# Will this change to a Trainium2 kernel pass its check?

The kernel runs 3 model parts in a row (falcon3, mt5d, qwen306) on the 8 cores of one Trainium2 chip. It is written with Tile and Bass and kept as a source tree under src/, which a build step joins into one file. The check builds it, runs it in the instruction-level simulator with the race detector on, and compares the outputs with a reference. The source before the change passes.

## The change

~~~diff
--- a/src/common/exchange.py
+++ b/src/common/exchange.py
@@ -26,6 +26,25 @@
         return self.send(dst, src, late, repeat=pattern)
     def scatter(self, dst, src, pattern):
         self.send(dst, src, False, rearrange=pattern)
+    def relay(self, dst, slot, src):
+        near, far, passed = (self.free.pop(0) for _ in range(3))
+        for arm in self.tc.SwitchCoreId([mybir.EngineType.Pool], n=ARMS):
+            rank = arm.logical % 8
+            partner, half = rank ^ 4, [rank - rank % 4 + i for i in range(4)]
+            def put(who, r, sem, src):
+                target = core_of(arm, r)
+                self.cc.remote_dma(slot(who), src, remote_sem=sem, pid=target.pnc, routing_id=target.rid, dma_engine_mask=route(arm, rank, r))
+            def arrives(sem, sources, what, **how):
+                self.cc.wait_inc(sem, sum(route(arm, r, rank).bit_count() for r in sources), acquire=[what], **how)
+            put(rank, partner, far, src)
+            for r in half:
+                put(rank, r, near, src)
+            arrives(far, [partner], slot(partner), block_collective=True)
+            for r in half:
+                if r != rank:
+                    put(partner, r, passed, slot(partner))
+            arrives(near, half, dst)
+            arrives(passed, [r for r in half if r != rank], dst)
     def to_first(self, dst, slot, src):
         sem = self.free.pop(0)
         for arm in self.tc.SwitchCoreId([mybir.EngineType.Pool], n=ARMS):
@@ -34,20 +53,6 @@
                                dma_engine_mask=route(arm, rank, 0))
             if rank == 0:
                 self.cc.wait_inc(sem, sum(route(arm, r, 0).bit_count() for r in range(8)), acquire=[dst])
-    def probe(self, k, dst, src, outs):
-        sems = [self.free.pop(0) for _ in range(8)]
-        for arm in self.tc.SwitchCoreId([mybir.EngineType.Pool], n=ARMS):
-            rank, target = arm.logical % 8, core_of(arm, 0)
-            self.cc.remote_dma(dst[rank][:], src, remote_sem=sems[rank], pid=target.pnc, routing_id=target.rid,
-                               dma_engine_mask=route(arm, rank, 0))
-            if rank == 0:
-                for r in range(8):
-                    self.cc.wait_inc(sems[r], route(arm, r, 0).bit_count(), acquire=[dst[r][:]])
-    def log(self, k, dst, outs):
-        for r in range(1, 8):
-            k.nc.gpsimd.tensor_copy(outs[0][:], dst[r][:])
-        for r in range(7, 0, -1):
-            k.nc.scalar.copy(outs[1][:], dst[r][:])
     def close(self):
         self.block.__exit__(None, None, None)
 
--- a/src/mt5d/load.py
+++ b/src/mt5d/load.py
@@ -19,6 +19,8 @@
     for n in names:
         paired(k, "w" + n, "w_" + n, 3)
 def third(k):
+    plain(k, "wo", "w_o", 3)
+    paired(k, "wcq", "w_cq", 3)
     plain(k, "wco", "w_co", 3)
     paired(k, "gate", "w_gate")
     paired(k, "up", "w_up")
--- a/src/mt5d/memory.py
+++ b/src/mt5d/memory.py
@@ -19,32 +19,29 @@
             mm = k.pe.matmul(b[:, 160 * m:160 * m + 160], p.wck[:, j, 128 * m:128 * m + 128], p.memT[:, j, :],
                              start=m == 0 and j == 0, stop=j == 5, skip_group_check=True)
     k.V.wait(k.P.up(mm))
-    k.V.up(k.dve.tensor_copy(p.ck[:], b[:, 0:480].rearrange("p (m n) -> p m n", m=3)))
+    k.V.up(k.dve.tensor_copy(p.ckv[:, 0:480], b[:, 0:480]))
 def project_values(k):
     p = k.m
     k.P.wait(*p.w_in["wcv"])
-    for t, n, dst, bank in ((0, 128, p.cv, 7), (1, 32, p.cv2, 5)):
+    for t, n, dst, bank in ((0, 128, p.ckv[:, 480:864], 7), (1, 32, p.cv2[:], 5)):
         b = k.bank[bank]
         for j in range(6):
             mm = k.pe.matmul(b[0:n, 0:384], p.memT[:, j, 128 * t:128 * t + n], p.wcv[:, j, :], start=j == 0, stop=j == 5)
         k.A.wait(k.P.up(mm))
-        k.A.up(k.act.copy(dst[:], b[0:n, 0:384]))
-def send_keys(k):
+        k.A.up(k.act.copy(dst, b[0:n, 0:384]))
+def send(k):
     p = k.m
-    k.x.gather(p.ck_all[:], p.ck[:].rearrange("p m n -> p (m n)"), "R p f -> S p R f")
-def send_values(k):
-    p = k.m
-    k.x.gather(p.cv_all[:], p.cv[:], "R p f -> S p R f")
+    k.x.relay(p.ckv_all[:], lambda r: p.ckv_all[:, r, :], p.ckv[:])
     for u in range(2):
         k.x.gather(p.cv_tail[u][:], p.cv2[16 * u:16 * u + 16, :], "R p f -> S (R p) f")
 def keys(k, h, lo, hi):
     m, i = h // 2, h % 2
     a, j = m // 3, m % 3
-    return k.m.ck_all[64 * i:64 * i + 64, 4 * a:4 * a + 4, 160 * j + lo:160 * j + hi]
+    return k.m.ckv_all[64 * i:64 * i + 64, 4 * a:4 * a + 4, 160 * j + lo:160 * j + hi]
 def values(k, h):
     a, j = h // 6, h % 6
     dims = slice(64 * j, 64 * j + 64)
-    whole = [(k.m.cv_all[:, 4 * a + t, dims], slice(128), t) for t in range(4)]
+    whole = [(k.m.ckv_all[:, 4 * a + t, 480 + 64 * j:544 + 64 * j], slice(128), t) for t in range(4)]
     rows = slice(64 * a, 64 * a + 64)
     return whole + [(k.m.cv_tail[u][rows, dims], rows, 4 + (u ^ a)) for u in range(2)]
 
--- a/src/mt5d/plan.py
+++ b/src/mt5d/plan.py
@@ -9,12 +9,10 @@
         self.memT = D.take("m_memT", [128, 6, 160], BF16, (F_FRONT, M_QKV))
         self.wcv = D.take("m_wcv", [128, 6, 384], BF16, (F_FFN, M_QKV))
         X = a.region("X")
-        self.ck = X.take("m_ck", [128, 3, 160], BF16, (F_ATT, M_SELF))
-        self.cv = X.take("m_cv", [128, 384], BF16, (M_QKV, M_SELF))
+        self.ckv = X.take("m_ckv", [128, 864], BF16, (F_ATT, M_SELF))
         self.cv2 = X.take("m_cv2", [32, 384], BF16, (M_QKV, M_SELF))
-        self.ck_all = a.region("D").take("m_ck_all", [128, 8, 480], BF16, (M_QKV, M_CROSS))
         C = a.region("C")
-        self.cv_all = C.take("m_cv_all", [128, 8, 384], BF16, (M_SELF, M_CROSS))
+        self.ckv_all = C.take("m_ckv_all", [128, 8, 864], BF16, (M_SELF, M_CROSS))
         self.cv_tail = [C.take(f"m_cv_tail{u}", [128, 384], BF16, (M_SELF, M_CROSS)) for u in range(2)]
         A = a.region("A")
         for n, last in (("wq", M_QKV), ("wk", M_QKV), ("wv", M_QKV), ("wo", M_MID), ("wcq", M_MID)):
--- a/src/mt5d/qkv.py
+++ b/src/mt5d/qkv.py
@@ -1,6 +1,5 @@
 from src.common.kernel import ALU
 from src.common.products import columns, plain
-from src.mt5d import memory
 def begin(k, y0):
     p = k.m
     src = k.f.y0T[:, 0:6, :]
@@ -35,7 +34,6 @@
     p = k.m
     k.x.gather(p.k_all[:], p.k[:].rearrange("p i n -> p (i n)"), "R p f -> S p R f")
     last = [k.x.gather(p.v_all[u][:], p.v[5 * u::10, :], "R p f -> S (R p) f", late=u == 1) for u in range(2)][1]
-    memory.send_keys(k)
     k.x.arrive(last, block=True)
 def query(k, name, bank, factor=None, sums=None):
     p = k.m
--- a/src/qwen306/plan.py
+++ b/src/qwen306/plan.py
@@ -7,7 +7,7 @@
         self.v_past = B.take("q_v_past", [128, 16, 4, 128], BF16, (F_FFN2 + 1, Q_ATT))
         self.k_rows = B.take("q_k_rows", [128, 16, 4, 128], BF16, (F_FFN2 + 1, Q_QKV))
         self.kT = a.region("C", 16).take("q_kT", [128, 16, 512], BF16, (M_SELF, Q_ATT))
-        self.gate = a.region("C", 8).take("q_gate", [128, 8, 384], BF16, (M_SELF, Q_FFN))
+        self.gate = a.region("D").take("q_gate", [128, 8, 384], BF16, (M_SELF, Q_FFN))
         self.up = a.region("D", 7.5).take("q_up", [128, 8, 384], BF16, (M_SELF, Q_FFN))
         self.sum1 = a.region("X").take("q_sum1", [128, 8, 128], BF16, (M_CO, Q_OUT))
         self.sum2 = a.region("B0", 29.5).take("q_sum2", [128, 8, 128], BF16, (M_CO, Q_OUT))
--- a/src/schedule.py
+++ b/src/schedule.py
@@ -1,4 +1,3 @@
-from concourse import mybir
 from src.common.consts import Consts
 from src.common.exchange import Exchange
 from src.common.kernel import Kernel
@@ -65,21 +64,16 @@
         for group in (2, 3):
             load.gate_up(k, group)
         load.down(k)
-        m_load.first(k, "kv")
+        m_load.first(k, "k")
         ffn.finish(k, lambda: tables(k, SILU))
         down.first(k)
         down.product(k, (4, 5))
-        k.G.wait(p.down_in[7])
-        k.G.up(k.pool.memset(k.probe_src[:], 0.0))
-    k.x.probe(k, k.probe[1], k.probe_src[:], k.probe_out)
     down.send(k, 0)
-    k.x.log(k, k.probe[1], k.probe_out)
 def mt5d(k):
     p = k.m
     with Section(k):
         k.w.hold_sent(k.f.part[0])
-        m_load.first(k, "q")
-        m_load.plain(k, "wo", "w_o", 3)
+        m_load.first(k, "vq")
         p.h0_zero = k.G.up(k.pool.memset(p.h0[:], 0.0))
         down.product(k, range(6, 13))
     with Section(k):
@@ -94,12 +88,11 @@
     qkv.send(k)
     with Section(k):
         k.w.hold_sent(p.k)
-        m_load.paired(k, "wcq", "w_cq", 3)
         m_load.third(k)
         memory.project_values(k)
         qkv.query(k, "wq", 4, factor)
         warm(k, 3, 6)
-    memory.send_values(k)
+    memory.send(k)
     with Section(k):
         q_load.keys(k, 0, 4)
         m_attention.first(k)
@@ -185,14 +178,8 @@
     m.norm = Columns(k, m_config.TILES, m_config.COLS, m_config.DIM, m.sq, m.hg, m.r)
     q.norm = Columns(k, q_config.TILES, q_config.SEQ, q_config.DIM, q.sq, q.hg, q.r)
     k.turner = cache.Turner(k)
-    R = k.arena.region("K", 6.25)
-    sb = lambda name: R.take(name, [128, 16], mybir.dt.bfloat16, (0, 20))
-    k.probe = [[sb(f"probe{i}_{r}") for r in range(8)] for i in range(2)]
-    k.probe_src, k.probe_out = sb("probe_src"), (sb("probe_out"), sb("probe_out1"))
-    for t in (*k.probe[0], *k.probe[1], k.probe_src):
-        k.nc.gpsimd.memset(t[:], 0.0)
-    into = (*[t for i in range(2) for t in k.probe[i]], *f.mix_all, *f.x1_all, f.ssq_all, f.x1_own, *f.part_in, m.k_all, *m.v_all, m.ck_all, m.cv_all, *m.cv_tail, m.h_all, m.part_in, m.next_in, q.sum1, q.sum2)
-    k.x = Exchange(k, 31, [t[:] for t in into] + [t[:, :] for t in (k.y0_all, k.y1_all)])
+    into = (*f.mix_all, *f.x1_all, f.ssq_all, f.x1_own, *f.part_in, m.k_all, *m.v_all, m.ckv_all, *m.cv_tail, m.h_all, m.part_in, m.next_in, q.sum1, q.sum2)
+    k.x = Exchange(k, 24, [t[:] for t in into] + [t[:, :] for t in (k.y0_all, k.y1_all)])
     with tc.manual_schedule():
         falcon3(k)
         mt5d(k)
~~~

## Review

The change replaces two gathers by a relay in src/common/exchange.py. How does the exchange allocate semaphores, send, and wait for arrival?

~~~text
$ cat -n src/common/exchange.py | sed -n '1,75p'
1	from concourse import mybir
2	from concourse.libnrt import ArmIdentity, get_dma_mask_from_physical
3	ARMS = 128
4	def core_of(arm, rank):
5	    first = int(arm) - int(arm) % 8
6	    chip = [ArmIdentity(first + q, n=ARMS) for q in range(8)]
7	    return next(a.pa for a in chip if a.logical % 8 == rank)
8	def route(arm, source, target):
9	    return get_dma_mask_from_physical(core_of(arm, source).phys, core_of(arm, target).phys)
10	class Exchange:
11	    def __init__(self, k, sems, shared):
12	        self.tc = k.tc
13	        self.block = k.tc.collective(replica_groups=[list(range(8))], sems=sems, shared_outs=shared)
14	        self.cc = self.block.__enter__()
15	        self.free = list(self.cc.sems)
16	    def send(self, dst, src, late, **pattern):
17	        sem = self.free.pop(0)
18	        arrival = sem, self.cc.remote_dma_broadcast_einops(dst, src, remote_sem=sem, **pattern), dst
19	        if late:
20	            return arrival
21	        self.arrive(arrival)
22	    def arrive(self, arrival, block=False):
23	        sem, inc, dst = arrival
24	        self.cc.wait_inc(sem, inc, acquire=[dst], block_collective=block)
25	    def gather(self, dst, src, pattern, late=False):
26	        return self.send(dst, src, late, repeat=pattern)
27	    def scatter(self, dst, src, pattern):
28	        self.send(dst, src, False, rearrange=pattern)
29	    def to_first(self, dst, slot, src):
30	        sem = self.free.pop(0)
31	        for arm in self.tc.SwitchCoreId([mybir.EngineType.Pool], n=ARMS):
32	            rank, target = arm.logical % 8, core_of(arm, 0)
33	            self.cc.remote_dma(slot(rank), src, remote_sem=sem, pid=target.pnc, routing_id=target.rid,
34	                               dma_engine_mask=route(arm, rank, 0))
35	            if rank == 0:
36	                self.cc.wait_inc(sem, sum(route(arm, r, 0).bit_count() for r in range(8)), acquire=[dst])
37	    def probe(self, k, dst, src, outs):
38	        sems = [self.free.pop(0) for _ in range(8)]
39	        for arm in self.tc.SwitchCoreId([mybir.EngineType.Pool], n=ARMS):
40	            rank, target = arm.logical % 8, core_of(arm, 0)
41	            self.cc.remote_dma(dst[rank][:], src, remote_sem=sems[rank], pid=target.pnc, routing_id=target.rid,
42	                               dma_engine_mask=route(arm, rank, 0))
43	            if rank == 0:
44	                for r in range(8):
45	                    self.cc.wait_inc(sems[r], route(arm, r, 0).bit_count(), acquire=[dst[r][:]])
46	    def log(self, k, dst, outs):
47	        for r in range(1, 8):
48	            k.nc.gpsimd.tensor_copy(outs[0][:], dst[r][:])
49	        for r in range(7, 0, -1):
50	            k.nc.scalar.copy(outs[1][:], dst[r][:])
51	    def close(self):
52	        self.block.__exit__(None, None, None)
~~~

The exchange pops one semaphore per send from a fixed list (lines 15 and 17), and probe pops 8 (line 38). What order does src/schedule.py give the Mt5d sections and sends, and what do the third load and memory sends stand between?

~~~text
$ cat -n src/schedule.py | sed -n '81,160p'
81	        m_load.first(k, "q")
82	        m_load.plain(k, "wo", "w_o", 3)
83	        p.h0_zero = k.G.up(k.pool.memset(p.h0[:], 0.0))
84	        down.product(k, range(6, 13))
85	    with Section(k):
86	        tables(k, LN_EXP)
87	        qkv.begin(k, reduce.add_up(k, 0, 4, k.V))
88	        qkv.mask(k)
89	        down.product(k, (13,))
90	        factor = p.norm.factors(k.bank[5])
91	        down.product(k, (14, 15))
92	    with Section(k):
93	        qkv.keys_values(k, factor)
94	    qkv.send(k)
95	    with Section(k):
96	        k.w.hold_sent(p.k)
97	        m_load.paired(k, "wcq", "w_cq", 3)
98	        m_load.third(k)
99	        memory.project_values(k)
100	        qkv.query(k, "wq", 4, factor)
101	        warm(k, 3, 6)
102	    memory.send_values(k)
103	    with Section(k):
104	        q_load.keys(k, 0, 4)
105	        m_attention.first(k)
106	    with Section(k):
107	        m_attention.second(k)
108	        out.add_to_x(k, "wo", 7)
109	        p.norm.begin(p.x[:], "mt5d_g_c", p.x_in, p.h)
110	        warm(k, 2, 3)
111	        qkv.query(k, "wcq", 1, sums=0)
112	    with Section(k):
113	        cross.first(k)
114	    with Section(k):
115	        cross.second(k)
116	        out.add_to_x(k, "wco", 4)
117	        p.norm.begin(p.x[:], "mt5d_g_m", p.x_in)
118	        p.norm.scaled(k.bank[2], p.hn[:], (3, 3))
119	    k.x.gather(p.h_all[:], p.hn[:].rearrange("p i n -> p (i n)"), "R p f -> S p R f")
120	    down.send(k, 1)
121	    with Section(k):
122	        tables(k, GELU)
123	        k.w.hold_sent(p.hn)
124	        q_load.keys(k, 4, 8)
125	        q_load.front(k)
126	        q_load.values(k, 0, 6)
127	        k.turner.run(k, 7, (5, 6, 7))
128	    with Section(k):
129	        m_ffn.run(k)
130	    m_ffn.send(k)
131	def qwen306(k):
132	    p = k.q
133	    with Section(k):
134	        tables(k, LN_EXP)
135	        k.pool.memset(p.qrow[:], 0.0)
136	        k.pool.memset(p.sum2[:], 0.0)
137	        p.zeroed = k.G.up(k.pool.memset(p.qpad[:], 0.0))
138	        warm(k, 5, 2)
139	        reduce.add_up(k, 1, 6, k.A)
140	        k.turner.run(k, 9, (0, 1, 2, 3, 7))
141	        reduce.rows(k, (5, 6))
142	    reduce.send(k)
143	    with Section(k):
144	        k.w.hold_sent(k.m.part)
145	        q_load.values(k, 6, 8)
146	        q_load.rest(k)
147	        q_qkv.take_x(k, 4)
148	        warm(k, 7, 4)
149	        q_qkv.turn(k, *q_qkv.project(k, 5))
150	        warm(k, 7, 5)
151	        full, s2 = q_attention.scores(k)
152	        done = q_attention.rows(k, full, s2)
153	        warm(k, 5, 7)
154	        q_attention.mixed(k, done)
155	        q_ffn.parts(k, p.wo, p.mix, 2, 2, p.part[0], p.mix_in, p.w_in["wo"])
156	    q_ffn.send(k, p.sum1, p.part[0])
157	    k.is_first = k.sp.partition_id() == 0
158	    reduce.store(k)
159	    with Section(k):
160	        m_reduce.run(k, (3, 4))
~~~

Lines 95 to 102 place the third load and value sends after qkv.send. Hazards to trace are: semaphore total with 24, byte sharing in regions D, C and X, relay waits that meet other cores' increments, load order, and engine blocking. The schedule lines showed where tiles are used, but not how regions are placed. Where do regions and takes stand in src/?

~~~text
$ grep -rnE 'region\(|def take|F_FRONT|M_SELF *=|range\(2[0-9]\)' src
src/schedule.py:188:    R = k.arena.region("K", 6.25)
src/qwen306/plan.py:6:        B = a.region("B1")
src/qwen306/plan.py:9:        self.kT = a.region("C", 16).take("q_kT", [128, 16, 512], BF16, (M_SELF, Q_ATT))
src/qwen306/plan.py:10:        self.gate = a.region("C", 8).take("q_gate", [128, 8, 384], BF16, (M_SELF, Q_FFN))
src/qwen306/plan.py:11:        self.up = a.region("D", 7.5).take("q_up", [128, 8, 384], BF16, (M_SELF, Q_FFN))
src/qwen306/plan.py:12:        self.sum1 = a.region("X").take("q_sum1", [128, 8, 128], BF16, (M_CO, Q_OUT))
src/qwen306/plan.py:13:        self.sum2 = a.region("B0", 29.5).take("q_sum2", [128, 8, 128], BF16, (M_CO, Q_OUT))
src/qwen306/plan.py:14:        A = a.region("A")
src/qwen306/plan.py:21:        E = a.region("E", 0, 8)
src/qwen306/plan.py:45:        S = a.region("S", 8, 5)
src/qwen306/qkv.py:4:def take_x(k, bank):
src/common/stages.py:1:F_FRONT, F_ATT, F_WO, F_WO2, F_FFN, F_FFN2, F_DOWN, F_DOWN2 = range(8)
src/common/arena.py:29:    def region(self, name, at=0.0, size=None):
src/common/arena.py:38:    def take(self, name, shape, dtype, live):
src/common/consts.py:4:from src.common.stages import END, F_FRONT
src/common/consts.py:6:LIFE = (F_FRONT, END)
src/common/consts.py:18:        region = k.arena.region("K")
src/mt5d/plan.py:2:from src.common.stages import F_ATT, F_DOWN2, F_FFN, F_FFN2, F_FRONT, M_CO, M_CROSS, M_FFN, M_MID, M_OUT, M_QKV, M_SELF, Q_ATT, Q_QKV
src/mt5d/plan.py:6:        D = a.region("D")
src/mt5d/plan.py:7:        self.mem = D.take("m_mem", [128, 2, 768], BF16, (F_FRONT, F_ATT))
src/mt5d/plan.py:8:        self.wck = D.take("m_wck", [128, 6, 384], BF16, (F_FRONT, F_ATT))
src/mt5d/plan.py:9:        self.memT = D.take("m_memT", [128, 6, 160], BF16, (F_FRONT, M_QKV))
src/mt5d/plan.py:11:        X = a.region("X")
src/mt5d/plan.py:15:        self.ck_all = a.region("D").take("m_ck_all", [128, 8, 480], BF16, (M_QKV, M_CROSS))
src/mt5d/plan.py:16:        C = a.region("C")
src/mt5d/plan.py:19:        A = a.region("A")
src/mt5d/plan.py:22:        B = a.region("B0")
src/mt5d/plan.py:32:        S = a.region("S", 4, 4)
src/mt5d/plan.py:43:        S = a.region("S", 13, 8)
src/mt5d/plan.py:49:        S = a.region("S", 13, 8)
src/mt5d/plan.py:51:        over_k = a.region("B0", 18)
src/mt5d/plan.py:53:        self.hn = a.region("E", 8, 1).take("m_hn", [128, 6, 24], BF16, (M_CO, M_FFN))
src/mt5d/plan.py:54:        O = a.region("B0", 0, 9)
src/falcon3/plan.py:2:from src.common.stages import F_ATT, F_DOWN, F_FFN, F_FFN2, F_FRONT, F_WO, F_WO2, M_MID, M_OUT, M_QKV, M_SELF, Q_QKV
src/falcon3/plan.py:3:EARLY = (F_FRONT, F_FRONT)
src/falcon3/plan.py:8:        A = a.region("A")
src/falcon3/plan.py:12:        self.wo = A.take("f_wo", [128, 16, 256], BF16, (F_FRONT, F_WO2))
src/falcon3/plan.py:13:        B = a.region("B0"), a.region("B1")
src/falcon3/plan.py:14:        self.gate, self.up = ([r.take(f"f_{n}{g}", [128, 4, 1024], BF16, (F_FRONT, F_FFN)) for g in range(4)] for r, n in zip(B, ("gate", "up")))
src/falcon3/plan.py:15:        self.down = a.region("C").take("f_down", [128, 8, 2048], BF16, (F_FRONT, M_QKV))
(57 lines in all)
~~~

The list showed f_down in region C with a life through M_QKV, and qwen306 tiles placed in C, D, X and B0 next to the Mt5d tiles. How does src/common/arena.py place tiles, and does it refuse or merely share overlapping lives?

~~~text
$ cat -n src/common/arena.py | sed -n '1,80p'
1	from concourse import mybir
2	KIB = 1024
3	REGIONS = {"K": 7, "A": 48, "B0": 32, "B1": 32, "C": 32, "D": 15, "E": 18, "S": 21, "X": 2.5}
4	F32, BF16 = mybir.dt.float32, mybir.dt.bfloat16
5	SIZE = {F32: 4, BF16: 2}
6	def row_bytes(shape, dtype):
7	    size = SIZE[dtype]
8	    for n in shape[1:]:
9	        size *= n
10	    return size
11	class Arena:
12	    def __init__(self, nc):
13	        self.nc, self.total = nc, int(sum(REGIONS.values()) * KIB)
14	        self.base = -(-nc._sbuf_addr_for_side(None) // 32) * 32
15	        self.slab = nc.alloc_sbuf_tensor("slab", [128, self.total], mybir.dt.uint8)
16	        self.taken, self.constants = [], set()
17	        self.bank = [nc.alloc_psum_tensor(f"bank{i}", [128, 512], F32) for i in range(8)]
18	        self.tensors = {b.name: b for b in self.bank}
19	    def place(self, name, shape, dtype, at, live):
20	        end = at + row_bytes(shape, dtype)
21	        assert at % 32 == 0 and end <= self.total, (name, at, end)
22	        for other, lo, hi, span in self.taken:
23	            apart = at >= hi or end <= lo or live[0] > span[1] or span[0] > live[1]
24	            assert apart, f"{name} {at}..{end} {live} meets {other} {lo}..{hi} {span}"
25	        self.taken.append((name, at, end, live))
26	        t = self.nc.alloc_sbuf_tensor_at(name, list(shape), dtype, offset=self.base + at)
27	        self.tensors[t.name] = t
28	        return t
29	    def region(self, name, at=0.0, size=None):
30	        names = list(REGIONS)
31	        start = int(sum(REGIONS[n] for n in names[:names.index(name)]) * KIB)
32	        end = start + int(REGIONS[name] * KIB)
33	        at = start + int(at * KIB)
34	        return Region(self, at, end if size is None else at + int(size * KIB))
35	class Region:
36	    def __init__(self, arena, at, end):
37	        self.arena, self.at, self.end = arena, at, end
38	    def take(self, name, shape, dtype, live):
39	        t = self.arena.place(name, shape, dtype, self.at, live)
40	        self.at += -(-row_bytes(shape, dtype) // 32) * 32
41	        assert self.at <= self.end, f"{name}: region over by {self.at - self.end}"
42	        return t
~~~

The arena lines show that the lives of tiles that share bytes must not overlap. By row bytes, ckv_all takes 8x864x2 = 13824 and the two tails 2x384x2 = 1536, 15360 in all, below q_kT at 16384 of C. The placement of q_gate at D takes 8x384x2 = 6144 bytes, below q_up at 7680, over m_mem and m_wck that end at F_ATT. The earlier lines left open what the collective does with acquired tiles and block_collective. Where are remote_dma, wait_inc and block_collective defined in lib/concourse?

~~~text
$ grep -rnE 'block_collective|def wait_inc|def remote_dma|shared_outs' lib/concourse
(library or docs, not printed)
~~~

The exchange lines showed each send taking one semaphore from the list. What is the complete list of sends in src/, to count the semaphores against 24, and where are the renamed tiles used?

~~~text
$ grep -rnE 'k\.x\.|\bx\.(gather|scatter|to_first)|ck_all|cv_all|\.cv\b|\.ck\b|probe|send_keys|send_values' src
src/schedule.py:73:        k.G.up(k.pool.memset(k.probe_src[:], 0.0))
src/schedule.py:74:    k.x.probe(k, k.probe[1], k.probe_src[:], k.probe_out)
src/schedule.py:76:    k.x.log(k, k.probe[1], k.probe_out)
src/schedule.py:102:    memory.send_values(k)
src/schedule.py:119:    k.x.gather(p.h_all[:], p.hn[:].rearrange("p i n -> p (i n)"), "R p f -> S p R f")
src/schedule.py:174:    k.x.to_first(p.sum2[:], lambda r: p.sum2[:, r, :], p.part[1][:])
src/schedule.py:190:    k.probe = [[sb(f"probe{i}_{r}") for r in range(8)] for i in range(2)]
src/schedule.py:191:    k.probe_src, k.probe_out = sb("probe_src"), (sb("probe_out"), sb("probe_out1"))
src/schedule.py:192:    for t in (*k.probe[0], *k.probe[1], k.probe_src):
src/schedule.py:194:    into = (*[t for i in range(2) for t in k.probe[i]], *f.mix_all, *f.x1_all, f.ssq_all, f.x1_own, *f.part_in, m.k_all, *m.v_all, m.ck_all, m.cv_all, *m.cv_tail, m.h_all, m.part_in, m.next_in, q.sum1, q.sum2)
src/schedule.py:200:    k.x.close()
src/qwen306/ffn.py:10:    k.x.gather(dst[:], src[:], "R p f -> S p R f")
src/common/exchange.py:37:    def probe(self, k, dst, src, outs):
src/mt5d/reduce.py:17:    k.x.to_first(k.y1_all[:, :], lambda r: k.y1_all[24 * r:24 * r + 24, :], k.m.y1r[:])
src/mt5d/plan.py:12:        self.ck = X.take("m_ck", [128, 3, 160], BF16, (F_ATT, M_SELF))
src/mt5d/plan.py:13:        self.cv = X.take("m_cv", [128, 384], BF16, (M_QKV, M_SELF))
src/mt5d/plan.py:15:        self.ck_all = a.region("D").take("m_ck_all", [128, 8, 480], BF16, (M_QKV, M_CROSS))
src/mt5d/plan.py:17:        self.cv_all = C.take("m_cv_all", [128, 8, 384], BF16, (M_SELF, M_CROSS))
src/mt5d/memory.py:22:    k.V.up(k.dve.tensor_copy(p.ck[:], b[:, 0:480].rearrange("p (m n) -> p m n", m=3)))
src/mt5d/memory.py:26:    for t, n, dst, bank in ((0, 128, p.cv, 7), (1, 32, p.cv2, 5)):
src/mt5d/memory.py:32:def send_keys(k):
src/mt5d/memory.py:34:    k.x.gather(p.ck_all[:], p.ck[:].rearrange("p m n -> p (m n)"), "R p f -> S p R f")
src/mt5d/memory.py:35:def send_values(k):
src/mt5d/memory.py:37:    k.x.gather(p.cv_all[:], p.cv[:], "R p f -> S p R f")
src/mt5d/memory.py:39:        k.x.gather(p.cv_tail[u][:], p.cv2[16 * u:16 * u + 16, :], "R p f -> S (R p) f")
src/mt5d/memory.py:43:    return k.m.ck_all[64 * i:64 * i + 64, 4 * a:4 * a + 4, 160 * j + lo:160 * j + hi]
src/mt5d/memory.py:47:    whole = [(k.m.cv_all[:, 4 * a + t, dims], slice(128), t) for t in range(4)]
src/mt5d/ffn.py:38:    k.x.gather(p.next_in[:], p.next[:].rearrange("p i n -> p (i n)"), "R p f -> S p R f")
src/mt5d/ffn.py:39:    k.x.scatter(p.part_in[:], p.part[:].rearrange("p s i n -> p s (i n)"), "R p S f -> S p R f")
src/mt5d/qkv.py:36:    k.x.gather(p.k_all[:], p.k[:].rearrange("p i n -> p (i n)"), "R p f -> S p R f")
src/mt5d/qkv.py:37:    last = [k.x.gather(p.v_all[u][:], p.v[5 * u::10, :], "R p f -> S (R p) f", late=u == 1) for u in range(2)][1]
src/mt5d/qkv.py:38:    memory.send_keys(k)
src/mt5d/qkv.py:39:    k.x.arrive(last, block=True)
src/falcon3/down.py:34:    k.x.scatter(k.f.part_in[i][:], k.f.part[i][:], "R p S f -> S p R f")
src/falcon3/reduce.py:24:    k.x.to_first(k.y0_all[:, :], lambda r: k.y0_all[32 * r:32 * r + 32, :], k.f.y0r[:])
src/falcon3/attention.py:51:    k.x.gather(k.f.mix_all[t][:], k.f.mix[t][:], "R p f -> S p R f")
src/falcon3/wo.py:39:    k.x.gather(k.f.x1_all[t][:], k.f.x1g[t][:], "R p f -> S p R f")
src/falcon3/wo.py:41:    k.x.gather(k.f.ssq_all[:], k.f.ssq[:], "R p f -> S (R p) f")
src/falcon3/wo.py:43:    k.x.scatter(k.f.x1_own[:], k.f.x1b[:], "R p S f -> S p R f")
~~~

The listing of lib/concourse placed wait_inc at lines 727 to 806 of lib/concourse/tile.py. How does the wait hold later sends?

~~~text
$ cat -n lib/concourse/tile.py | sed -n '670,749p'
(library or docs, not printed)
~~~

The listing placed the body of wait_inc below line 746 of lib/concourse/tile.py. Which dependencies does a non-blocking wait carry?

~~~text
$ cat -n lib/concourse/tile.py | sed -n '750,829p'
(library or docs, not printed)
~~~

The tile.py lines say a blocking wait holds the collective's later sends on Pool, and that a wait on one of the block's own semaphores without block_collective executes nothing itself, while whatever this core afterwards reads from or writes to the acquired buffers waits for the arrivals. Moving the weight loads could open reads before arrival. Which marks does src/mt5d/qkv.py wait for on wq, wk and wv?

~~~text
$ cat -n src/mt5d/qkv.py | sed -n '1,60p'
1	from src.common.kernel import ALU
2	from src.common.products import columns, plain
3	from src.mt5d import memory
4	def begin(k, y0):
5	    p = k.m
6	    src = k.f.y0T[:, 0:6, :]
7	    p.norm.begin(src, "mt5d_g_a", y0, p.h)
8	    k.G.wait(y0)
9	    p.x_in = k.G.up(k.pool.tensor_copy(p.x[:], src))
10	def mask(k):
11	    c = k.c
12	    k.dve.tensor_scalar(k.m.mask[:], c.key_at[:], c.core[:, 0:1], -1.0e30, ALU.is_gt, ALU.mult)
13	def factored(k, out, bank, full, factor):
14	    n = out.shape[2]
15	    k.V.wait(full, factor)
16	    b = k.bank[bank][:, 0:192].rearrange("p (i n) -> p i n", i=6)[:, :, 0:n]
17	    return k.V.up(k.dve.tensor_tensor(out, b, k.m.r[:, 0:n].unsqueeze(1).to_broadcast([128, 6, n]), ALU.mult))
18	def keys_values(k, factor):
19	    p = k.m
20	    k.V.wait(factor, p.h0_zero)
21	    apart = p.h0[:].rearrange("p i (j u n) -> p i j u n", u=2, n=5)[:, :, :, :, 0]
22	    halves = "p i (u j) -> p i j u"
23	    wide = p.r[:, 0:24].unsqueeze(1).to_broadcast([128, 6, 24]).rearrange(halves, u=2)
24	    h0 = k.V.up(k.dve.tensor_tensor(apart, p.h[:, :, 0:24].rearrange(halves, u=2), wide, ALU.mult))
25	    k.P.wait(p.norm.ready, *p.w_in["wk"])
26	    factored(k, p.k[:], 6, columns(k, k.bank[6], p.wk, p.h, 6, 6, 32, plain), factor)
27	    k.P.wait(h0, *p.w_in["wv"])
28	    for bank, lo, hi, line, copy in ((7, 0, 512, k.V, k.dve.tensor_copy), (5, 512, 768, k.A, k.act.copy)):
29	        b = k.bank[bank]
30	        for j in range(6):
31	            mm = k.pe.matmul(b[0:120, 0:hi - lo], p.h0[:, j, :], p.wv[:, j, lo:hi], start=j == 0, stop=j == 5)
32	        line.wait(k.P.up(mm))
33	        line.up(copy(p.v[:, lo:hi], b[0:120, 0:hi - lo]))
34	def send(k):
35	    p = k.m
36	    k.x.gather(p.k_all[:], p.k[:].rearrange("p i n -> p (i n)"), "R p f -> S p R f")
37	    last = [k.x.gather(p.v_all[u][:], p.v[5 * u::10, :], "R p f -> S (R p) f", late=u == 1) for u in range(2)][1]
38	    memory.send_keys(k)
39	    k.x.arrive(last, block=True)
40	def query(k, name, bank, factor=None, sums=None):
41	    p = k.m
42	    w = getattr(p, name)
43	    if sums is not None:
44	        factor = p.norm.factors(k.bank[sums])
45	    k.P.wait(p.norm.ready, *p.w_in[name])
46	    p.q_in = factored(k, p.q[:], bank, columns(k, k.bank[bank], w, p.h, 6, 6, 32, plain), factor)
~~~

The diff drops the Pool wait for p.down_in[7] with the probe. Which waits does src/falcon3/down.py itself have for down_in, which engines work there, and what marks its last reads of f_down?

~~~text
$ cat -n src/falcon3/down.py | sed -n '1,40p'
1	from src.common.tokens import pairs
2	from src.falcon3.config import MT5
3	def move(k, i, b, full):
4	    p = k.f
5	    line, copy = (k.V, k.dve.tensor_copy) if i % 2 else (k.A, k.act.copy)
6	    line.wait(full)
7	    part, first = (p.part[0], 0) if i < MT5 else (p.part[1], MT5)
8	    for at, n in ((0, 24), (24, 8)):
9	        src = b[:, 8 * at:8 * at + 8 * n].rearrange("p (s n) -> p s n", s=8)
10	        to = 32 * (i - first) + at
11	        last = copy(part[:, :, to:to + n], src)
12	    p.bank_free[i % 4] = line.up(last)
13	def matmul(k, i, j):
14	    p = k.f
15	    k.P.wait(p.hid_in[j], p.down_in[j])
16	    return k.pe.matmul(k.bank[i % 4][:, 0:256], p.down[:, j, pairs(i)], p.hid[:, j, :], start=j == 0, stop=j == 7)
17	def first(k):
18	    p = k.f
19	    k.P.wait(*(p.bank_free[i] for i in range(4)))
20	    for j in range(8):
21	        for i in range(4):
22	            mm = matmul(k, i, j)
23	            if j == 7:
24	                move(k, i, k.bank[i], k.P.up(mm))
25	def product(k, tiles):
26	    p = k.f
27	    for i in tiles:
28	        k.P.wait(p.bank_free[i % 4])
29	        for j in range(8):
30	            mm = matmul(k, i, j)
31	        p.tile_in[i] = k.P.up(mm)
32	        move(k, i, k.bank[i % 4], p.tile_in[i])
33	def send(k, i):
34	    k.x.scatter(k.f.part_in[i][:], k.f.part[i][:], "R p S f -> S p R f")
~~~

The matmul lines wait down_in[j] themselves, and keys_values and query wait wk, wv and w_in by name. The tile.py lines pass acquire to gpsimd.remote_wait_inc with data_deps_only, leaving open how two markers on one buffer combine. What does docs/ say of remote_dma, of waits that execute nothing, and of acquiring one buffer twice?

~~~text
$ grep -rnE 'remote_dma\b|remote_dma\(|wait_inc|acquire=|SwitchCoreId' docs
(library or docs, not printed)
~~~

The list in docs/ pointed to line 120 of trainium-docs/programming-models/02-tile.md. Still open are the combination of two markers on ckv_all, the wait in out.py, and the readers in cross. Does the check accept the changed kernel?

## Verdict

1. The change replaces two gathers by one relay, removes the probe, moves q_gate to D and loads wv and wo in later sections.
2. Bytes: ckv_all and tails take 13824 + 1536 = 15360, below q_kT at 16384 in C (mt5d/plan.py 16-18, qwen306/plan.py 9). X holds 1728 + 768 = 2496 of 2560. q_gate ends at 6144, before q_up at 7680, over m_mem and m_wck, which end at F_ATT. Arena.place asserts lives (arena.py 22-24).
3. Remote writes over f_down: the blocking arrival in qkv.py 39 stays ahead of the relay. Each peer's p.v comes from PE work behind down.product (schedule.py 91-94), so f_down reads are over.
4. Counts: 31 - 8 - 2 + 3 = 24. far, near and passed are separate semaphores, each awaited once for the sum of its masks.
5. Blocking: far waits for the partner's first put, which needs no relay arrival, so no cycle appears. Forwarding follows that Pool wait.
6. Loads: qkv.py 25, 27 and 45 wait for wk, wv and the query weights; down.py 15 waits for down_in. The out.py wait was not read.
7. The weightiest risk is near and passed both acquiring ckv_all. Marker code and cross were not read, so these remain open, with low weight.

Forecast: passes.

## The check

~~~text
tile_stack_falcon3_mt5d_qwen306.py: 41 modules, 1729 lines
Relative error of output 0 in the simulator: 4.502e-03
Relative error of output 1 in the simulator: 7.238e-03
Relative error of output 2 in the simulator: 7.353e-03
1 passed
~~~

## What the pass rests on

The check accepted the change, with errors from 4.502e-03 to 7.353e-03. The wait on passed at the end of relay seems likely to carry most, unless later sends order those arrivals. How many completion semaphores does Tile give sends in lib/concourse/tile.py?

~~~text
$ grep -rnE 'DMA-complete|dma_complete|num_.*dma.*sem|remote_dma_sems|n_dma_sems|dma_sems' lib/concourse
(library or docs, not printed)
~~~

The section on cross was never read, so the reader of the forwarded slots is unproved. Which engine in src/mt5d/cross.py reads keys and values, and what does it wait for before?

~~~text
$ cat -n src/mt5d/cross.py | sed -n '1,60p'
1	from src.common import softmax
2	from src.common.arena import BF16
3	from src.common.kernel import X
4	from src.common.warm import warm
5	from src.mt5d import memory, out
6	from src.mt5d.config import SCALE
7	def scores(k, g):
8	    p = k.m
9	    b = (k.bank[2 * g], k.bank[2 * g + 1])
10	    k.P.wait(p.q_in)
11	    for i in range(4):
12	        h = 4 * g + i
13	        half = slice(64 * (h % 2), 64 * (h % 2) + 64)
14	        for u, n in ((0, 128), (1, 32)):
15	            out = b[u][32 * i:32 * i + 32, 0:4 * n].rearrange("p (r n) -> p r n", r=4)
16	            mm = k.pe.matmul(out, p.q[half, h // 2, :], memory.keys(k, h, 128 * u, 128 * u + n), start=True, stop=True)
17	    return k.P.up(mm)
18	def exps(k, g, full):
19	    p = k.m
20	    b = (k.bank[2 * g], k.bank[2 * g + 1])
21	    m, r, m2, r2 = (p.small[:, 4 * g + i:4 * g + i + 1] for i in range(4))
22	    k.V.wait(full)
23	    k.dve.reduce_max(m, b[0][:], X)
24	    ready = softmax.shift(k, m, SCALE, k.V.up(k.dve.reduce_max(m2, b[1][:, 0:128], X)), m2)
25	    softmax.exps(k, p.cp[g][:, 0:512], b[0][:], m, SCALE, r, ready)
26	    tails = p.cp[g][:, 512:640].rearrange("p (u b n) -> p b u n", u=2, b=4)
27	    return softmax.exps(k, tails, b[1][:, 0:128].rearrange("p (b u n) -> p b u n", b=4, u=2), m, SCALE, r2, ready)
28	def turned(k, g, rows, free):
29	    p = k.m
30	    b = k.bank[6 + g % 2].bitcast(BF16)
31	    k.P.wait(rows, free)
32	    for t in range(5):
33	        k.pe.transpose(b[:, 128 * t:128 * t + 128], p.cp[g][:, 128 * t:128 * t + 128], k.c.ident[:])
34	    for u in range(2):
35	        full = k.pe.transpose(b[64 - 64 * u:128 - 64 * u, 640:768], p.cp[g][:, 512 + 64 * u:576 + 64 * u], k.c.ident[:])
36	    k.V.wait(k.P.up(full))
37	    return k.V.up(k.dve.tensor_copy(p.cpT[g][:], b[:, 0:768].rearrange("p (t n) -> p t n", t=6)))
38	def first(k):
39	    p = k.m
40	    full = [scores(k, g) for g in range(3)]
41	    p.exps = [exps(k, g, full[g]) for g in range(3)]
42	    warm(k, 7, 8)
43	def second(k):
44	    p = k.m
45	    exp = p.exps
46	    rows = [softmax.divide(k, p.cp[g][:], p.small[:, 4 * g + 1:4 * g + 2], exp[g], p.small[:, 4 * g + 3:4 * g + 4], k.A if g == 1 else None)
47	            for g in range(3)]
48	    turns = []
49	    for g in range(3):
50	        turns.append(turned(k, g, rows[g], turns[0] if g == 2 else None))
51	    k.P.wait(exp[0])
52	    def product(h, out):
53	        g, i = h // 4, h % 4
54	        k.P.wait(turns[g])
55	        for n, (values, keys, t) in enumerate(memory.values(k, h)):
56	            mm = k.pe.matmul(out, values, p.cpT[g][keys, t, 32 * i:32 * i + 32], start=n == 0, stop=n == 5, skip_group_check=True)
57	        return mm
58	    out.mix(k, (0, 1), product)
~~~

What do relay's last lines in src/common/exchange.py say?

~~~text
$ cat -n src/common/exchange.py | sed -n '27,58p'
27	    def scatter(self, dst, src, pattern):
28	        self.send(dst, src, False, rearrange=pattern)
29	    def relay(self, dst, slot, src):
30	        near, far, passed = (self.free.pop(0) for _ in range(3))
31	        for arm in self.tc.SwitchCoreId([mybir.EngineType.Pool], n=ARMS):
32	            rank = arm.logical % 8
33	            partner, half = rank ^ 4, [rank - rank % 4 + i for i in range(4)]
34	            def put(who, r, sem, src):
35	                target = core_of(arm, r)
36	                self.cc.remote_dma(slot(who), src, remote_sem=sem, pid=target.pnc, routing_id=target.rid, dma_engine_mask=route(arm, rank, r))
37	            def arrives(sem, sources, what, **how):
38	                self.cc.wait_inc(sem, sum(route(arm, r, rank).bit_count() for r in sources), acquire=[what], **how)
39	            put(rank, partner, far, src)
40	            for r in half:
41	                put(rank, r, near, src)
42	            arrives(far, [partner], slot(partner), block_collective=True)
43	            for r in half:
44	                if r != rank:
45	                    put(partner, r, passed, slot(partner))
46	            arrives(near, half, dst)
47	            arrives(passed, [r for r in half if r != rank], dst)
48	    def to_first(self, dst, slot, src):
49	        sem = self.free.pop(0)
50	        for arm in self.tc.SwitchCoreId([mybir.EngineType.Pool], n=ARMS):
51	            rank, target = arm.logical % 8, core_of(arm, 0)
52	            self.cc.remote_dma(slot(rank), src, remote_sem=sem, pid=target.pnc, routing_id=target.rid,
53	                               dma_engine_mask=route(arm, rank, 0))
54	            if rank == 0:
55	                self.cc.wait_inc(sem, sum(route(arm, r, 0).bit_count() for r in range(8)), acquire=[dst])
56	    def close(self):
57	        self.block.__exit__(None, None, None)
~~~

The matching tile.py lines call the DMA-complete semaphores few and give no count. cross.py lines 16 and 56 read keys and values on PE with no mark for the forwarded slots of their own, and exchange.py line 47 holds the wait on passed. Does the race detector report those reads once that wait is gone?

The wait on passed (exchange.py line 47) announces the three slots of the other half that the cores of this half forward (lines 43 to 45). The relay's other two waits count far and near, which those forwarded sends do not raise. The matmuls of cross.py lines 16 and 56 read ckv_all through memory.keys and memory.values. Without line 47 nothing read so far orders those reads behind the forwarded writes, so the race detector should report a data race on m_ckv_all, although the bytes have likely landed by then.

~~~diff
--- a/src/common/exchange.py
+++ b/src/common/exchange.py
@@ -44,7 +44,6 @@
                 if r != rank:
                     put(partner, r, passed, slot(partner))
             arrives(near, half, dst)
-            arrives(passed, [r for r in half if r != rank], dst)
     def to_first(self, dst, slot, src):
         sem = self.free.pop(0)
         for arm in self.tc.SwitchCoreId([mybir.EngineType.Pool], n=ARMS):
~~~

Data race: the build should accept the kernel, and the race detector should raise RaceCondition between a forwarded remote write into m_ckv_all and a PE matmul of the cross attention that reads it.

~~~text
tile_stack_falcon3_mt5d_qwen306.py: 41 modules, 1728 lines
E   concourse.bass_interp.WorkerRaceCondition: Worker process crashed during simulation: 1 (exit code 1), 2 (exit code 1), 3 (exit code 1), 5 (exit code 1), 6 (exit code 1), 7 (exit code 1), 8 (exit code 1)
E   Worker 1 raised bass_rust.RaceCondition: Multi-core race on timed_kernel/m_ckv_all_178: prior op issued by core 3, current op issued by core 0 (detected on core 0)
E   READ(timed_kernel/m_ckv_all_178) without proper synchronization with prior op WRITE(timed_kernel/m_ckv_all_178) that updates collective_12_88 to 16, but this READ only waited on collective_12_88 >= 0.
E   Prior Instruction I-2050 :  PL RemoteDMAHostgenTriggerAnt wait:S[DMAHOSTGEN0_88]>=64 out=[dt.bfloat16@timed_kernel/m_ckv_all_178_set+6048:[[6912, 128], [1, 864]]] in=[dt.bfloat16@timed_kernel/m_ckv_all_178_set+6048:[[6912, 128], [1, 864]]] local_sem_update=SyncUpdate(sync_type='semaphore', id=139, ant_name='DMAHOSTGEN0_88', update_mode='sem-add-imm', update_value=16, update_reg=None) dma_engine_masks=[65535] alu_ops=[0] n_srcs=[1] n_dsts=[1] dst_core_ids=[4] dst_routing_ids=[0] dst_write_sems=[127] dst_write_sem_names=['collective_12_88'] src_core_ids=[256] src_read_sems=[256] src_read_sem_names=['']  layer=timed_kernel
E   Current Instruction I-3504 :  PE Matmult out=[dt.float32@bank2_set+32768:[[512, 32], [1, 512]]] in=[dt.bfloat16@timed_kernel/m_ckv_all_178_set+3456:[[6912, 64], [864, 4], [1, 128]], dt.bfloat16@timed_kernel/m_q_201_set+96:[[192, 64], [1, 32]]] start_tensor_calc=True stop_tensor_calc=True tile_size=(64, 32) tile_position=(0, 64)  layer=timed_kernel
E   Prior WRITE AP: PhysicalAccessPattern(ap=[[6912, 128], [1, 864]], offset=6048, dtype=dt.bfloat16, dynamic_ap_info=None, memref='timed_kernel/m_ckv_all_178', memsetref='timed_kernel/m_ckv_all_178_set', shape_register=None, bass_ap=None)
E   Current READ AP: PhysicalAccessPattern(ap=[[6912, 64], [864, 4], [1, 128]], offset=3456, dtype=dt.bfloat16, dynamic_ap_info=None, memref='timed_kernel/m_ckv_all_178', memsetref='timed_kernel/m_ckv_all_178_set', shape_register=None, bass_ap=None)
E   Shadow view of prior WRITE:1491
E   Shadow view of current READ:1526
E   Prior Instruction Traceback:
E     File "test_sim_stack_falcon3_mt5d_qwen306.py", line 1161, in test_tile_stack_falcon3_mt5d_qwen306
E       _rtest()
E     File "test_sim_stack_falcon3_mt5d_qwen306.py", line 867, in test_tile_stack_falcon3_mt5d_qwen306
E       _ret = tile_stack_falcon3_mt5d_qwen306_kernel(tc, ins, outs)
E     File "src/main.py:6, in tile_stack_falcon3_mt5d_qwen306_kernel
E       schedule__run(tc, ins, outs)
E     File "src/schedule.py:185, in schedule__run
E       schedule__mt5d(k)
E     File "src/schedule.py:95, in schedule__mt5d
E       mt5d_memory__send(k)
E     File "src/mt5d/memory.py:34, in mt5d_memory__send
E       k.x.relay(p.ckv_all[:], lambda r: p.ckv_all[:, r, :], p.ckv[:])
E     File "src/common/exchange.py:45, in relay
E       put(partner, r, passed, slot(partner))
E     File "src/common/exchange.py:36, in put
E       self.cc.remote_dma(slot(who), src, remote_sem=sem, pid=target.pnc, routing_id=target.rid, dma_engine_mask=common_exchange__route(arm, rank, r))
E     File "concourse/tile.py", line 1128, in remote_dma
E   Current Instruction Traceback:
E     File "test_sim_stack_falcon3_mt5d_qwen306.py", line 1161, in test_tile_stack_falcon3_mt5d_qwen306
E       _rtest()
E     File "test_sim_stack_falcon3_mt5d_qwen306.py", line 867, in test_tile_stack_falcon3_mt5d_qwen306
E       _ret = tile_stack_falcon3_mt5d_qwen306_kernel(tc, ins, outs)
E     File "src/main.py:6, in tile_stack_falcon3_mt5d_qwen306_kernel
E       schedule__run(tc, ins, outs)
E     File "src/schedule.py:185, in schedule__run
E       schedule__mt5d(k)
E     File "src/schedule.py:106, in schedule__mt5d
E       mt5d_cross__first(k)
E     File "src/mt5d/cross.py:40, in mt5d_cross__first
...
E     File "src/common/lines.py:42, in call
E       return method(*args, **kw)
E   caused by RuntimeError: in instruction I-3504: OpDebugInfo(OpDebugInfoData { op_name: None, tensorizer_id: None, filename: Some("tile_stack_falcon3_mt5d_qwen306.py"), lineno: Some(88), bass_funcname: Some("common_lines__Engine.__getattr__.<locals>.call"), kernel_name: Some("test_tile_stack_falcon3_mt5d_qwen306:timed_kernel"), 
E   (The other workers' errors are in this exception's `raised`, and on stderr.)
1 failed
~~~

## Why

In relay of src/common/exchange.py each core forwards its partner's slot of m_ckv_all to the other three cores of its half, raising passed there, and line 47 announces those arrivals with the whole tile in acquire. With that line the check passed; with it alone removed, the race detector raised RaceCondition: core 3's forwarded write at offset 6048, slot 7, met core 0's PE matmul reading from offset 3456, slots 4 to 7. That read had waited on collective_12_88 only for >= 0, while the write raises it to 16. The runs do not isolate the far and near waits, the blocking arrival in qkv.send or the placement of q_gate. Here the versions that announced each send's arrivals on the receiving core passed, and the one without the wait on passed raced.

Read before the verdict: src/common/exchange.py:1-75, src/schedule.py:81-160, src/common/arena.py:1-80, lib/concourse/tile.py:670-749, lib/concourse/tile.py:750-829, src/mt5d/qkv.py:1-60, src/falcon3/down.py:1-40.
